# Will this change to a Trainium2 kernel pass its check?

The kernel runs 4 model parts in a row (lintf, samvit, mingru, tinystar) on the 8 cores of one Trainium2 chip. It is written with Tile and Bass and kept as a source tree under src/, which a build step joins into one file. The check builds it, runs it in the instruction-level simulator with the race detector on, and compares the outputs with a reference. The source before the change passes.

## The change

~~~diff
--- a/src/mingru/windows.py
+++ b/src/mingru/windows.py
@@ -26,5 +26,5 @@
     turned = bf16(p.bank[3])[:, 0 : 4 * N].rearrange("p (k r) -> p k r", k=4)
     piece = p.dve.after(m).tensor_copy(t("m.piece"), turned[:, :, 0 : C.SENT])
     low.free, twin.free, high.free, p.bank[3].free = y, s, c, piece
-    return piece, c
+    return piece
 
--- a/src/schedule.py
+++ b/src/schedule.py
@@ -65,12 +65,13 @@
             p.stream.through("s.down1", after=heads.here)
             s_mlp.early(p, mT)
             part = s_mlp.stage(p, heads)
+            exchange.to_first(p, "y0", [(p.gathered["y0"], t("l.pair")[:, 1, :])], None)
             halves = exchange.scatter(p, "halves", t("s.halves"), t("s.part"), part, "R (m S j) c -> S (R m j) c", m=4, j=4)
             p.stream.through("m.gate", after=halves.here)
         with p.section("mingru"):
             p.act.engine.preload_act_table(FN.Silu)
             ahead(p)
-            piece, y1 = m_windows.stage(p, None)
+            piece = m_windows.stage(p, None)
             pieces = exchange.gather(p, "pieces", t("m.pieces"), t("m.piece").rearrange("p k r -> p (k r)"), piece)
             p.stream.through("m.up", after=pieces.here)
             t_keys.turn(p, range(0, 12), (4, 5, 6, 7), t_keys.double(p))
@@ -81,12 +82,11 @@
             m_mlp.early(p)
             warm.spin(p, 1, 12)
             m_mlp.stage(p, trail)
-            exchange.to_first(p, "outs", [(p.gathered["y0"], t("l.pair")[:, 1, :]), (p.gathered["y1"], t("m.y1"))], y1)
         with p.section("tinystar"):
             t_query.prepare(p)
             p.stream.through("t.vn")
             q, k, v = t_query.stage(p)
-            exchange.gather(p, "y2", p.gathered["y2"], t("m.y2"), None)
+            exchange.to_first(p, "y1y2", [(p.gathered["y1"], t("m.y1")), (p.gathered["y2"], t("m.y2"))], None)
             mT = t_attend.stage(p, q, k, v)
             h2 = t_mlp.project(p, mT)
             h2s = exchange.gather(p, "h2s", t("t.h2s"), t("t.h2T").rearrange("p k r -> p (k r)"), h2)
~~~

## Review

The diff moves the copies of y0 and y1 to other points of the schedule, sends y2 at its old point by to_first in place of gather, and passes None where y1 was passed. Where is exchange.to_first defined, which callers does it have, and where do l.pair, m.y1, m.y2 and gathered occur in src/?

~~~text
$ grep -rnE 'to_first|l\.pair|m\.y1|m\.y2|gathered' src
src/tinystar/query.py:32:    x = t("m.y2")[:B, :]
src/tinystar/residual.py:13:        for a, b in ((t("m.y2")[:B, cols], t("ident")[:B, :B]), bias):
src/samvit/attend.py:23:    m = p.dve.tensor_copy(t("s.x"), t("l.pair")[:, bass.ds(side, 1), :])
src/schedule.py:44:        p.gathered = slots.gathered(p)
src/schedule.py:56:            rows = exchange.swap(p, "rows", t("l.pair")[:, 0, :], t("l.pair")[:, 1, :], y)
src/schedule.py:84:            exchange.to_first(p, "outs", [(p.gathered["y0"], t("l.pair")[:, 1, :]), (p.gathered["y1"], t("m.y1"))], y1)
src/schedule.py:89:            exchange.gather(p, "y2", p.gathered["y2"], t("m.y2"), None)
src/schedule.py:96:            outputs.by_rank(p, p.outs[0], p.gathered["y0"])
src/schedule.py:97:            outputs.by_fours(p, p.outs[1], p.gathered["y1"], 0, 16, 0)
src/schedule.py:98:            outputs.by_fours(p, p.outs[2], p.gathered["y2"], 7, 3, 0)
src/schedule.py:99:            outputs.by_fours(p, p.outs[2], p.gathered["y2"], 0, 7, 3)
src/common/slots.py:5:    ("l.pair", (128, 2, 512), BF16),
src/common/slots.py:15:def gathered(p):
src/common/slots.py:16:    return {n: p.nc.dram_tensor("gathered_" + n, list(s), BF16)[:, :, :] for n, s in OUTPUTS.items()}
src/common/outputs.py:1:def by_rank(p, out, gathered):
src/common/outputs.py:2:    p.nc.sync.dma_start(out=out.rearrange("(r p) f -> p r f", p=128), in_=gathered)
src/common/outputs.py:3:def by_fours(p, out, gathered, first, count, at):
src/common/outputs.py:5:    mine = gathered.rearrange("(m j) r f -> m j r f", j=4)
src/common/exchange.py:42:def to_first(p, name, pieces, ready):
src/common/exchange.py:51:        for gathered, mine in pieces:
src/common/exchange.py:52:            pool.remote_dma(gathered[:, rank, :], mine, remote_sem=arrived, local_sem=sent, pid=first.pnc, routing_id=first.rid, dma_engine_mask=mask)
src/common/exchange.py:58:    for gathered, mine in pieces:
src/common/exchange.py:59:        p.foreign += [(arrived, len(pieces) * TO_FIRST, gathered), (sent, len(pieces) * 16, mine)]
src/mingru/windows.py:18:    y = p.dve.after(a).tensor_copy(t("m.y1")[:, 0:512], low.ap[:N, :])
src/mingru/windows.py:23:    xn = p.dve.after(y, s).scalar_tensor_tensor(t("m.xn"), t("m.y1")[:, 0:512], root, t("m.ga"), ALU.mult, ALU.mult)
src/mingru/windows.py:24:    c = p.act.after(c).copy(t("m.y1")[:, 512:768], high.ap[:N, 0:256])
src/mingru/mlp.py:16:    chain(p, residual(p), [(t("m.order"), t("m.y1")[:, 0:512]), bias_row(p, t("m.rows"), 0, ALL, C.ROWS)], p.bank[RESIDUAL].free, part="first")
src/mingru/mlp.py:45:    return p.dve.after(m).tensor_copy(t("m.y2"), residual(p))
src/mingru/plan.py:25:    *pack("act", 0, (A, T), [("m.y1", (64, 768), BF16)]),
src/mingru/plan.py:45:        ("m.y2", (40, 512), BF16),
src/lintf/mlp.py:34:    return p.dve.after(m).tensor_copy(t("l.pair")[:, 1, :], bank.ap)
~~~

The grep showed to_first at src/common/exchange.py line 42, its single caller line 84 of src/schedule.py, and its parts at lines 51 to 59. Following it into src/common/exchange.py: how do to_first, gather and scatter treat the ready argument, which engine and queue do they use, and what do the p.foreign entries of line 59 record?

~~~text
$ cat -n src/common/exchange.py | sed -n '1,62p'
1	from concourse.libnrt import CoreAddress, get_dma_mask_from_physical, logical_to_physical_core_id
2	from concourse.replica_groups import get_cc_xor_peer_info
3	from src.common.isa import GROUP
4	from src.common.lanes import Mark
5	CORES_PER_NODE = 128
6	TO_FIRST = 4 * 16 + 4 * 8
7	class Sent:
8	    def __init__(self, here, there):
9	        self.here, self.there = here, there
10	def _semaphores(p, name):
11	    return [p.tc.alloc_semaphore(f"{name}_{end}", fresh=True) for end in ("in", "out")]
12	def _track(p, arrived, n, dst, sent, m, src):
13	    p.foreign += [(arrived, n, dst), (sent, m, src)]
14	    return Sent(Mark(sent, m), Mark(arrived, n))
15	def flat(marks):
16	    if isinstance(marks, (list, tuple)):
17	        return [m for part in marks for m in flat(part)]
18	    return [] if marks is None else [marks]
19	def _broadcast(p, name, dst, src, ready, **how):
20	    arrived, sent = _semaphores(p, name)
21	    pool, last = p.nc.gpsimd, flat(ready)
22	    p.pool.after(last[:-1])
23	    if not p.entered:
24	        how["bir_kernel_barrier"], p.entered = GROUP, True
25	    trigger = pool.remote_dma_broadcast_einops(dst, src, remote_sem=arrived, local_sem=sent, **how)
26	    if last:
27	        trigger.wait_op(last[-1].sem, last[-1].count, "sem-ge")
28	    return _track(p, arrived, trigger.ins.remote_sem_inc(), dst, sent, pool.remote_dma_broadcast_local_sem_inc, src)
29	def gather(p, name, every, mine, ready):
30	    return _broadcast(p, name, every, mine, ready, repeat="R p f -> S p R f")
31	def scatter(p, name, out, mine, ready, pattern="R p S f -> S p R f", **sizes):
32	    return _broadcast(p, name, out, mine, ready, rearrange=pattern, sizes=sizes or None)
33	def swap(p, name, theirs, mine, ready):
34	    arrived, sent = _semaphores(p, name)
35	    pool = p.nc.gpsimd
36	    for arm in pool.switch_core_id(n=CORES_PER_NODE):
37	        peer = get_cc_xor_peer_info(arm.logical, 4)
38	        pool.wait_ge(ready.sem, ready.count)
39	        pool.remote_dma(theirs, mine, remote_sem=arrived, local_sem=sent, pid=peer.peer_pid, routing_id=peer.peer_routing_id, dma_engine_mask=peer.peer_dma_mask)
40	    n = bin(peer.peer_dma_mask).count("1")
41	    return _track(p, arrived, n, theirs, sent, n, mine)
42	def to_first(p, name, pieces, ready):
43	    arrived, sent = _semaphores(p, name)
44	    pool = p.nc.gpsimd
45	    for arm in pool.switch_core_id(n=CORES_PER_NODE):
46	        rank = arm.logical % 8
47	        here, there = (logical_to_physical_core_id(k) for k in (arm.logical, arm.logical - rank))
48	        first, mask = CoreAddress.from_physical(there), get_dma_mask_from_physical(here, there)
49	        for m in flat(ready):
50	            pool.wait_ge(m.sem, m.count)
51	        for gathered, mine in pieces:
52	            pool.remote_dma(gathered[:, rank, :], mine, remote_sem=arrived, local_sem=sent, pid=first.pnc, routing_id=first.rid, dma_engine_mask=mask)
53	        own = len(pieces) * bin(mask).count("1")
54	        if rank:
55	            pool.nop().then_inc(arrived, len(pieces) * TO_FIRST)
56	        if own < len(pieces) * 16:
57	            pool.nop().then_inc(sent, len(pieces) * 16 - own)
58	    for gathered, mine in pieces:
59	        p.foreign += [(arrived, len(pieces) * TO_FIRST, gathered), (sent, len(pieces) * 16, mine)]
~~~

Lines 42 to 59 of exchange.py showed that ready=None leaves out the pool.wait_ge of line 50, so no explicit wait stands before remote_dma, and that p.foreign collects the arrived and sent counts. The p object comes with every one of these routines. How does the program object hold p.foreign?

~~~text
$ cat -n src/common/program.py | sed -n '1,70p'
1	from contextlib import contextmanager
2	from src.common.arena import Arena
3	from src.common.lanes import EPOCH, Lane
4	from src.common.stream import Stream
5	class Bank:
6	    def __init__(self, ap):
7	        self.ap, self.free = ap, None
8	class Program:
9	    def __init__(self, tc, ins, outs, plan, stack):
10	        self.tc, self.nc = tc, tc.nc
11	        nc = tc.nc
12	        self.ins = {k: v[tuple(slice(None) for _ in v.shape)] for k, v in ins.items()}
13	        self.outs = [v[:, :] for v in outs]
14	        engines = dict(pe=nc.tensor, act=nc.scalar, dve=nc.vector, pool=nc.gpsimd)
15	        self.lanes = {k: Lane(k, e, tc.alloc_semaphore("lane_" + k)) for k, e in engines.items()}
16	        self.pe, self.act, self.dve, self.pool = (self.lanes[k] for k in engines)
17	        self.arena = Arena(tc, plan, stack)
18	        self.pairs = self.arena.pairs
19	        self.bank = [Bank(self.pairs[i // 2][:, i % 2, :]) for i in range(8)]
20	        self.stream = Stream(self)
21	        self.entered = False
22	    def t(self, name):
23	        return self.arena.ap(name)
24	    @contextmanager
25	    def section(self, name):
26	        done = {}
27	        EPOCH[0] += 1
28	        with self.tc.tile_critical(name=name, done=done):
29	            for lane in self.lanes.values():
30	                lane.begin()
31	            for bank in self.bank:
32	                bank.free = None
33	            self.stream.begin()
34	            self.finished, self.foreign = {}, []
35	            yield
36	            self.stream.finish(done)
37	            for sem, count, ap in self.foreign:
38	                done.setdefault((sem, count), []).append(whole(ap))
39	            for lane in self.lanes.values():
40	                assert lane.covered, f"{name}: the last instructions of {lane.name} raise nothing"
41	                if lane.count:
42	                    late = [whole(a) for n, a in lane.touched.items() if n not in self.finished]
43	                    done.setdefault((lane.sem, lane.count), []).extend(late)
44	            for tensor, mark in self.finished.values():
45	                done.setdefault((mark.sem, mark.count), []).append(tensor)
46	    def finish(self, ap, mark):
47	        self.finished[ap.tensor.name] = (whole(ap), mark)
48	def whole(ap):
49	    t = ap.tensor
50	    return t[tuple(slice(None) for _ in t.shape)]
~~~

Lines 24 to 45 of program.py showed that section resets p.foreign at its start and hands its counts to done of that section's tile_critical, so a transfer is tied to its own section. The diff moves transfers between sections of src/schedule.py. Which sections hold the new and old transfer points, and what stands around each on the Pool engine's order?

~~~text
$ cat -n src/schedule.py | sed -n '28,104p'
28	def fill(p, core):
29	    first, second = s_loads.batches(p, core)
30	    m_own, m_late = m_loads.batches(p)
31	    vec, kn, vn, t_first, t_late = t_loads.batches(p, core)
32	    for batches in (first, second, m_own[1:], [kn], m_own[:1], [vec], m_late, t_first, [vn], t_late):
33	        p.stream.add(batches)
34	def ahead(p):
35	    m_scan.ahead(p)
36	    t_query.ahead(p)
37	    p.dve.tensor_scalar(p.t("t.eighth"), p.t("t.rows")[0:2, :], 0.125, None, ALU.mult)
38	def run(tc, ins, outs):
39	    with ExitStack() as stack, tc.manual_schedule():
40	        p = Program(tc, ins, outs, PLAN, stack)
41	        t, nc = p.t, p.nc
42	        p.stream.add(l_loads.batches(p))
43	        side = nc.vector.snap(nc.vector.partition_id() // 4)
44	        p.gathered = slots.gathered(p)
45	        with p.section("lintf"):
46	            p.stream.through("l.rows2")
47	            core = nc.sync.partition_id()
48	            fill(p, core)
49	            consts.make(p)
50	            nc.gpsimd.remote_dma_hostgen_rebase()
51	            k, mine = l_attend.stage(p)
52	            states = exchange.gather(p, "states", t("l.states"), t("l.mine").rearrange("p j f -> p (j f)"), mine)
53	            p.stream.through("s.rows", after=states.here)
54	            y = l_mlp.stage(p, l_mix.stage(p, k, states))
55	            warm.spin(p, 0, 10)
56	            rows = exchange.swap(p, "rows", t("l.pair")[:, 0, :], t("l.pair")[:, 1, :], y)
57	            p.stream.through("s.far", after=rows.here)
58	        with p.section("samvit"):
59	            s_attend.ahead(p)
60	            s_attend.prepare(p)
61	            qk, v = s_attend.stage(p, side)
62	            m_windows.prepare(p)
63	            mT = s_scores.stage(p, qk, v)
64	            heads = exchange.swap(p, "heads", t("s.other"), t("s.mT").rearrange("p j r -> p (j r)"), mT)
65	            p.stream.through("s.down1", after=heads.here)
66	            s_mlp.early(p, mT)
67	            part = s_mlp.stage(p, heads)
68	            halves = exchange.scatter(p, "halves", t("s.halves"), t("s.part"), part, "R (m S j) c -> S (R m j) c", m=4, j=4)
69	            p.stream.through("m.gate", after=halves.here)
70	        with p.section("mingru"):
71	            p.act.engine.preload_act_table(FN.Silu)
72	            ahead(p)
73	            piece, y1 = m_windows.stage(p, None)
74	            pieces = exchange.gather(p, "pieces", t("m.pieces"), t("m.piece").rearrange("p k r -> p (k r)"), piece)
75	            p.stream.through("m.up", after=pieces.here)
76	            t_keys.turn(p, range(0, 12), (4, 5, 6, 7), t_keys.double(p))
77	            warm.spin(p, 1, 7)
78	            g = m_scan.stage(p, pieces)
79	            trail = exchange.scatter(p, "trail", t("m.gT"), t("m.g"), g)
80	            p.stream.through("m.down", after=trail.here)
81	            m_mlp.early(p)
82	            warm.spin(p, 1, 12)
83	            m_mlp.stage(p, trail)
84	            exchange.to_first(p, "outs", [(p.gathered["y0"], t("l.pair")[:, 1, :]), (p.gathered["y1"], t("m.y1"))], y1)
85	        with p.section("tinystar"):
86	            t_query.prepare(p)
87	            p.stream.through("t.vn")
88	            q, k, v = t_query.stage(p)
89	            exchange.gather(p, "y2", p.gathered["y2"], t("m.y2"), None)
90	            mT = t_attend.stage(p, q, k, v)
91	            h2 = t_mlp.project(p, mT)
92	            h2s = exchange.gather(p, "h2s", t("t.h2s"), t("t.h2T").rearrange("p k r -> p (k r)"), h2)
93	            warm.spin(p, 6, 12)
94	            p.stream.hold(h2s.here)
95	        with tc.If(core == 0):
96	            outputs.by_rank(p, p.outs[0], p.gathered["y0"])
97	            outputs.by_fours(p, p.outs[1], p.gathered["y1"], 0, 16, 0)
98	            outputs.by_fours(p, p.outs[2], p.gathered["y2"], 7, 3, 0)
99	            outputs.by_fours(p, p.outs[2], p.gathered["y2"], 0, 7, 3)
100	        with p.section("tinystar_mlp"):
101	            shares = exchange.scatter(p, "shares", t("t.shares"), t("t.part"), t_mlp.stage(p, h2s), "R p (S c) -> S p R c")
102	            exchange.gather(p, "all", t("t.all"), t("t.y"), t_total.stage(p, shares))
103	        nc.scalar.dma_start(out=p.outs[3], in_=t("t.all").rearrange("p s c -> p (s c)"))
~~~

The schedule with the diff has y0 leaving in samvit before halves, y1 leaving in tinystar after t_query.stage. Hazards to settle: memory of m.y1 reused while y1 is being sent; l.pair overwritten; pool reading m.y1 or m.y2 without a wait. The first grep placed m.y1 at src/mingru/plan.py line 25. What phases and offsets do m.y1 and m.y2 hold there?

~~~text
$ cat -n src/mingru/plan.py | sed -n '1,60p'
1	from src.common.arena import pack
2	from src.common.isa import BF16, F32
3	FIRST, A, G, M, T = "l_attend", "m_scan", "m_gates", "m_mlp", "t_attend"
4	PLAN = [
5	    *pack("const", 8608, (FIRST, M), [
6	        ("m.vec", (2, 128), BF16),
7	        ("m.cols", (128, 3), F32),
8	        ("m.rows", (1, 512), BF16),
9	        ("m.ga", (64, 512), BF16),
10	        ("m.gm", (40, 512), BF16),
11	        ("m.fold", (128, 64), BF16),
12	        ("m.order", (64, 40), BF16),
13	    ]),
14	    *pack("w3", 0, (FIRST, M), [
15	        ("m.wy", (128, 4, 128), BF16),
16	        ("m.wu", (128, 4, 128), BF16),
17	        ("m.wf", (128, 4, 128), BF16),
18	        ("m.wo", (128, 8, 512), BF16),
19	    ]),
20	    *pack("w1", 0, ("s_attend", M), [
21	        ("m.gate", (128, 4, 1536), BF16),
22	        ("m.up", (128, 4, 1536), BF16),
23	        ("m.down", (128, 12, 512), BF16),
24	    ]),
25	    *pack("act", 0, (A, T), [("m.y1", (64, 768), BF16)]),
26	    *pack("act", 2048, (A, M), [
27	        ("m.total", (64, 2), F32),
28	        ("m.junk", (64, 512), BF16),
29	        ("m.xn", (64, 512), BF16),
30	        ("m.piece", (128, 4, 48), BF16),
31	    ]),
32	    *pack("act", 5120, (A, M), [
33	        ("m.th", (128, 320), F32),
34	        ("m.keep", (128, 320), F32),
35	        ("m.feed", (128, 320), F32),
36	        ("m.trail", (128, 320), F32),
37	        ("m.side", (128, 320), F32),
38	        ("m.g", (128, 8, 40), BF16),
39	    ]),
40	    *pack("act", 12288, (A, T), [
41	        ("m.xn2", (40, 512), BF16),
42	        ("m.h2T", (128, 4, 40), BF16),
43	        ("m.sg", (128, 12, 40), F32),
44	        ("m.hid", (128, 12, 40), BF16),
45	        ("m.y2", (40, 512), BF16),
46	        ("m.yT", (128, 2, 4, 40), BF16),
47	    ]),
48	]
~~~

Lines 25 and 40 to 47 of src/mingru/plan.py place m.y1 at act offset 0 and m.y2 in the pack at 12288, both with phases m_scan to t_attend. The phase name t_attend points to the tinystar plan. Which tiles of src/tinystar/plan.py lie on the act region from t_attend or before, and at what offsets?

~~~text
$ cat -n src/tinystar/plan.py | sed -n '1,60p'
1	from src.common.arena import pack
2	from src.common.isa import BF16, F32
3	FIRST, A, M, S = "l_attend", "t_attend", "t_mlp", "t_sum"
4	PLAN = [
5	    *pack("const", 12192, (FIRST, S), [
6	        ("t.wide", (4, 768), BF16),
7	        ("t.tall", (9, 128), BF16),
8	        ("t.cols", (128, 58), F32),
9	        ("t.rows", (4, 768), BF16),
10	        ("t.eighth", (2, 768), BF16),
11	        ("t.pick", (12, 96), F32),
12	        ("t.sel", (12, 96), BF16),
13	        ("t.swap", (128, 128), BF16),
14	    ]),
15	    *pack("w4", 0, (FIRST, A), [
16	        ("t.kn", (128, 12, 6, 64), BF16),
17	        ("t.vn", (128, 12, 6, 64), BF16),
18	        ("t.kT", (128, 12, 3, 128), BF16),
19	    ]),
20	    *pack("w1", 36864, ("s_attend", A), [
21	        ("t.wq", (128, 6, 768), BF16),
22	        ("t.wk", (128, 6, 2, 64), BF16),
23	        ("t.wv", (128, 6, 64), BF16),
24	    ]),
25	    *pack("w2", 20480, ("m_scan", S), [
26	        ("t.wo", (128, 6, 768), BF16),
27	        ("t.up", (128, 6, 384), BF16),
28	        ("t.down", (128, 3, 768), BF16),
29	    ]),
30	    *pack("act", 2048, (A, S), [
31	        ("t.xn", (12, 768), BF16),
32	        ("t.hT", (128, 6, 12), BF16),
33	        ("t.hf", (128, 6, 12), F32),
34	        ("t.qT", (128, 6, 12), BF16),
35	        ("t.qq", (128, 12, 32), BF16),
36	        ("t.yT", (128, 6, 12), BF16),
37	        ("t.vnew", (12, 64), BF16),
38	        ("t.top", (128, 3), F32),
39	        ("t.tot", (128, 3, 2), F32),
40	        ("t.inv", (128, 3), F32),
41	        ("t.mix", (128, 3, 64), BF16),
42	        ("t.mT", (128, 6, 12), BF16),
43	        ("t.h2T", (128, 6, 12), BF16),
44	        ("t.x1", (12, 768), BF16),
45	        ("t.hid", (128, 3, 96), BF16),
46	    ]),
47	    *pack("w2", 0, (A, S), [
48	        ("t.pr", (128, 3, 2, 384), BF16),
49	        ("t.prT", (128, 3, 6, 128), BF16),
50	    ]),
51	    *pack("w2", 9216, (M, S), [
52	        ("t.part", (96, 768), BF16),
53	        ("t.y", (96, 96), BF16),
54	        ("t.sum", (96, 96), F32),
55	    ]),
56	]
~~~

Lines 30 to 46 of src/tinystar/plan.py put the tinystar act tiles from 2048 on, above m.y1, which by line 25 of the mingru plan ends at 64 rows of 768 times 2 = 1536 bytes, and below 12288. Line 5 of src/common/slots.py names l.pair. Which pack calls and slot entries exist over the whole of src/, and which region holds l.pair?

~~~text
$ grep -rnE 'pack\(|l\.pair|SLOTS|PHASES|^[A-Z, ]+ = .*"[lsmt]_|REGIONS|tile_critical|release|EPOCH|touched|covered|class (Arena|Lane|Mark)' src
src/tinystar/plan.py:3:FIRST, A, M, S = "l_attend", "t_attend", "t_mlp", "t_sum"
src/tinystar/plan.py:5:    *pack("const", 12192, (FIRST, S), [
src/tinystar/plan.py:15:    *pack("w4", 0, (FIRST, A), [
src/tinystar/plan.py:20:    *pack("w1", 36864, ("s_attend", A), [
src/tinystar/plan.py:25:    *pack("w2", 20480, ("m_scan", S), [
src/tinystar/plan.py:30:    *pack("act", 2048, (A, S), [
src/tinystar/plan.py:47:    *pack("w2", 0, (A, S), [
src/tinystar/plan.py:51:    *pack("w2", 9216, (M, S), [
src/samvit/plan.py:3:FIRST, A, M = "l_attend", "s_attend", "s_mlp"
src/samvit/plan.py:5:    *pack("const", 3456, (FIRST, M), [
src/samvit/plan.py:12:    *pack("w2", 0, (FIRST, M), [
src/samvit/plan.py:22:    *pack("act", 0, (A, M), [
src/samvit/plan.py:27:    *pack("act", 4096, (A, M), [
src/samvit/plan.py:37:    *pack("act", 11392, (A, M), [
src/samvit/attend.py:23:    m = p.dve.tensor_copy(t("s.x"), t("l.pair")[:, bass.ds(side, 1), :])
src/schedule.py:56:            rows = exchange.swap(p, "rows", t("l.pair")[:, 0, :], t("l.pair")[:, 1, :], y)
src/schedule.py:84:            exchange.to_first(p, "outs", [(p.gathered["y0"], t("l.pair")[:, 1, :]), (p.gathered["y1"], t("m.y1"))], y1)
src/common/slots.py:3:PLAN = pack("recv", 0, ("l_attend", "t_sum"), [
src/common/slots.py:5:    ("l.pair", (128, 2, 512), BF16),
src/common/arena.py:3:STAGES = ("l_attend", "l_mlp", "s_attend", "s_mlp", "m_scan", "m_gates", "m_mlp", "t_attend", "t_mlp", "t_sum")
src/common/arena.py:18:def pack(region, start, span, items):
src/common/arena.py:34:class Arena:
src/common/lanes.py:1:EPOCH = [0]
src/common/lanes.py:2:class Mark:
src/common/lanes.py:4:        self.sem, self.count, self.epoch = sem, count, EPOCH[0]
src/common/lanes.py:10:class Lane:
src/common/lanes.py:16:        self.count, self.covered, self.seen, self.touched = 0, True, {}, {}
src/common/lanes.py:21:            elif m is not None and m.epoch == EPOCH[0] and self.seen.get(id(m.sem), 0) < m.count:
src/common/lanes.py:28:            if tensor is not None and tensor.name not in self.touched:
src/common/lanes.py:29:                self.touched[tensor.name] = a
src/common/lanes.py:31:        self.covered = marked
src/common/consts.py:3:FIRST, LAST = "l_attend", "t_sum"
src/common/consts.py:4:PLAN = pack("const", 0, (FIRST, LAST), [
src/common/program.py:3:from src.common.lanes import EPOCH, Lane
src/common/program.py:27:        EPOCH[0] += 1
src/common/program.py:28:        with self.tc.tile_critical(name=name, done=done):
src/common/program.py:40:                assert lane.covered, f"{name}: the last instructions of {lane.name} raise nothing"
src/common/program.py:42:                    late = [whole(a) for n, a in lane.touched.items() if n not in self.finished]
src/mingru/plan.py:3:FIRST, A, G, M, T = "l_attend", "m_scan", "m_gates", "m_mlp", "t_attend"
src/mingru/plan.py:5:    *pack("const", 8608, (FIRST, M), [
(52 lines in all)
~~~

Line 3 of src/common/slots.py gives the recv region, with l.pair in it, the span l_attend to t_sum. The grep pointed to class Arena at src/common/arena.py line 34 and pack at line 18. How does the arena turn spans into tiles, does it release m.y1 or l.pair by stage or by section, and how are byte overlaps checked?

~~~text
$ cat -n src/common/arena.py | sed -n '1,70p'
1	from concourse import mybir
2	from src.common.isa import BF16, F32
3	STAGES = ("l_attend", "l_mlp", "s_attend", "s_mlp", "m_scan", "m_gates", "m_mlp", "t_attend", "t_mlp", "t_sum")
4	SIZES = {
5	    "const": 18176,
6	    "w1": 49152,
7	    "w2": 61440,
8	    "w3": 11264,
9	    "w4": 27648,
10	    "recv": 17664,
11	    "act": 22528,
12	}
13	START = {}
14	for _name, _size in SIZES.items():
15	    START[_name] = sum(SIZES[k] for k in START)
16	TOTAL = sum(SIZES.values())
17	WIDTH = {BF16: 2, F32: 4}
18	def pack(region, start, span, items):
19	    out, at = [], start
20	    for name, shape, dtype in items:
21	        free = WIDTH[dtype]
22	        for n in shape[1:]:
23	            free *= n
24	        out.append((name, START[region] + at, free, shape, dtype, (STAGES.index(span[0]), STAGES.index(span[1]))))
25	        at += (free + 31) // 32 * 32
26	    assert at <= SIZES[region], f"{region}: {at} bytes packed, {SIZES[region]} in the region"
27	    return out
28	def check(plan):
29	    assert len({p[0] for p in plan}) == len(plan), "two tensors of one name"
30	    for i, (a, at, n, _, _, span) in enumerate(plan):
31	        for b, bt, m, _, _, other in plan[:i]:
32	            if at < bt + m and bt < at + n and span[0] <= other[1] and other[0] <= span[1]:
33	                raise AssertionError(f"{a} and {b} share bytes in one stage")
34	class Arena:
35	    def __init__(self, tc, plan, stack):
36	        check(plan)
37	        nc = self.nc = tc.nc
38	        base = (nc.sbuf_base + 63) // 64 * 64
39	        pad = base - nc.sbuf_base
40	        stack.enter_context(nc.sbuf_tensor("arena", [128, TOTAL + pad], mybir.dt.uint8))
41	        self.plan = {p[0]: p for p in plan}
42	        self.base, self.placed = base, {}
43	        self.pairs = [stack.enter_context(nc.psum_tensor(f"pair{i}", [128, 2, 512], F32)) for i in range(4)]
44	    def ap(self, name):
45	        if name not in self.placed:
46	            _, at, _, shape, dtype, _ = self.plan[name]
47	            self.placed[name] = self.nc.alloc_sbuf_tensor_at(name, list(shape), dtype, offset=self.base + at)
48	        t = self.placed[name]
49	        return t[tuple(slice(None) for _ in shape_of(t))]
50	def shape_of(t):
51	    return t.shape
~~~

The same grep pointed to class Lane at src/common/lanes.py line 10 with touched at lines 28 and 29, which program.py lines 42 and 43 turn into done entries. Which accesses does a lane record, and would a remote_dma issued on p.nc.gpsimd outside the lane wait for the writers of m.y1, l.pair and m.y2?

~~~text
$ cat -n src/common/lanes.py | sed -n '1,50p'
1	EPOCH = [0]
2	class Mark:
3	    def __init__(self, sem, count):
4	        self.sem, self.count, self.epoch = sem, count, EPOCH[0]
5	class Quiet:
6	    def __init__(self, lane):
7	        self.lane = lane
8	    def __getattr__(self, op):
9	        return lambda *args, **how: self.lane.issue(op, False, args, how)
10	class Lane:
11	    def __init__(self, name, engine, sem):
12	        self.name, self.engine, self.sem = name, engine, sem
13	        self.quiet = Quiet(self)
14	        self.begin()
15	    def begin(self):
16	        self.count, self.covered, self.seen, self.touched = 0, True, {}, {}
17	    def after(self, *marks):
18	        for m in marks:
19	            if isinstance(m, (list, tuple)):
20	                self.after(*m)
21	            elif m is not None and m.epoch == EPOCH[0] and self.seen.get(id(m.sem), 0) < m.count:
22	                self.engine.wait_ge(m.sem, m.count)
23	                self.seen[id(m.sem)] = m.count
24	        return self
25	    def issue(self, op, marked, args, how):
26	        for a in (*args, *how.values()):
27	            tensor = getattr(a, "tensor", None)
28	            if tensor is not None and tensor.name not in self.touched:
29	                self.touched[tensor.name] = a
30	        inst = getattr(self.engine, op)(*args, **how)
31	        self.covered = marked
32	        if not marked:
33	            return None
34	        inst.then_inc(self.sem, 1)
35	        self.count += 1
36	        return Mark(self.sem, self.count)
37	    def __getattr__(self, op):
38	        return lambda *args, **how: self.issue(op, True, args, how)
~~~

Arena tiles are raw tensors at fixed offsets, so no slot is released; Lane.issue records each tensor it touches, while remote_dma on p.nc.gpsimd carries no lane wait. Whether Tile adds one remains open, as does the increment count for 40 rows of m.y2 in remote_dma. Where does the library define tile_critical and remote_dma?

~~~text
$ grep -rnE 'def (remote_dma|tile_critical|_?remote_dma_[a-z_]*|_?[a-z_]*critical[a-z_]*|switch_core_id)\b|dma_engine_mask.*(%|count|split)|(%|//).*(num_engines|n_engines|engine_count)' lib/concourse
(library or docs, not printed)
~~~

The grep pointed to lib/concourse/tile_rust.pyi line 849 for tile_critical, line 847 for wait_critical_data_deps, and bass_core_rust.pyi line 242 for remote_dma. Since ready is None at both new transfer points, does tile_critical make the Pool engine wait for data from earlier sections, and how does done attach counts to tensors?

~~~text
$ cat -n lib/concourse/tile_rust.pyi | sed -n '840,915p'
(library or docs, not printed)
~~~

The stub gives the signature of tile_critical and its done mapping from semaphore and count to access patterns, but not its wait rule, so that question stays open. Do the pages in docs/ say how critical sections wait for earlier data, also inside Switch arms, and how remote_dma counts its semaphore for a dma_engine_mask and a partition count such as 40?

~~~text
$ grep -rnE 'critical|done=|dma_engine_mask|engine_mask|remote_sem|remote_dma\b' docs
(library or docs, not printed)
~~~

The docs answered the wait question: with done, Tile has a body instruction wait for what earlier code did with the tensors it accesses, and an engine's waits for what stands behind its first branch in the body come ahead of that branch, so Switch arms are covered. They did not show how remote_dma counts for 40 rows; that stays open. Does the changed kernel pass the check?

## Verdict

1. The change sends y0 in samvit (one piece, no explicit wait) and y1 with y2 in tinystar (two pieces, no explicit wait); y2 formerly went out by gather.
2. y0: before, it left in mingru. Now the Pool engine has already executed pool.wait_ge(y) in the lintf swap (exchange.py 38), y being the DVE write of l.pair[:, 1, :] (lintf/mlp.py 34). l.pair lies in recv from l_attend to t_sum (slots.py 3), so check in arena.py refuses any overlap. Closed.
3. y1: before, the mark of the Act copy guarded the columns 512 to 768 of m.y1 that it writes. The DVE and Act writes (windows.py 18, 24) are recorded in touched and enter done (program.py 41-43); per the docs, what Pool has to wait for behind its first branch in tinystar is waited for ahead of it. m.y2 (mlp.py 45) is covered likewise. Closed.
4. Memory: m.y1 ends at 1536. Tinystar's act pack starts at 2048 and, padded to 32 bytes per tile, ends at 8160, below the pack at 12288 that holds m.y2. Closed.
5. Counts: arrived scales with len(pieces) times 96, sent with len(pieces) times 16, with nops filling both (exchange.py 53-59). Names differ, semaphores are fresh. Output reads on core 0 depend on gathered tensors in done.
6. Open and weightiest: whether remote_dma accepts 40 rows of m.y2 over 16 or 8 engines with one increment per engine; likely it does.
7. No wait on a later increment was seen, so a deadlock is unlikely.

Forecast: passes.

## The check

~~~text
tile_stack_lintf_samvit_mingru_tinystar.py: 46 modules, 1575 lines
Relative error of output 0 in the simulator: 2.730e-03
Relative error of output 1 in the simulator: 4.127e-03
Relative error of output 2 in the simulator: 5.179e-03
Relative error of output 3 in the simulator: 6.184e-03
1 passed
~~~

## What the pass rests on

The check passed with errors between 2.730e-03 and 6.184e-03, which also settles that 40 rows are accepted by remote_dma. The ready=None send of y1 and y2 stands behind the section boundary before tinystar, so a send ahead of that boundary is the next try. The grep for pack( named src/samvit/plan.py as a neighbour by region act: which tile occupies the bytes of m.y2 before mingru?

~~~text
$ cat -n src/samvit/plan.py | sed -n '1,55p'
1	from src.common.arena import pack
2	from src.common.isa import BF16, F32
3	FIRST, A, M = "l_attend", "s_attend", "s_mlp"
4	PLAN = [
5	    *pack("const", 3456, (FIRST, M), [
6	        ("s.wide", (4, 768), BF16),
7	        ("s.tall", (18, 128), BF16),
8	        ("s.cols", (128, 66), F32),
9	        ("s.rows", (3, 768), BF16),
10	        ("s.half", (3, 768), BF16),
11	    ]),
12	    *pack("w2", 0, (FIRST, M), [
13	        ("s.wq", (128, 6, 384), BF16),
14	        ("s.wk", (128, 6, 384), BF16),
15	        ("s.wv", (128, 6, 384), BF16),
16	        ("s.own", (128, 3, 768), BF16),
17	        ("s.far", (128, 3, 768), BF16),
18	        ("s.up", (128, 6, 1536), BF16),
19	        ("s.down", (128, 12, 768), BF16),
20	        ("s.hank", (128, 6, 128), BF16),
21	    ]),
22	    *pack("act", 0, (A, M), [
23	        ("s.x", (128, 1, 512), BF16),
24	        ("s.xn", (128, 768), BF16),
25	        ("s.mT", (128, 3, 128), BF16),
26	    ]),
27	    *pack("act", 4096, (A, M), [
28	        ("s.hT", (128, 6, 128), BF16),
29	        ("s.qT", (128, 3, 128), BF16),
30	        ("s.kT", (128, 3, 128), BF16),
31	        ("s.v", (128, 6, 64), BF16),
32	        ("s.top", (128, 2, 3), F32),
33	        ("s.sum", (128, 2, 3), F32),
34	        ("s.pr", (128, 2, 3, 128), BF16),
35	        ("s.prT", (128, 2, 3, 128), BF16),
36	    ]),
37	    *pack("act", 11392, (A, M), [
38	        ("s.xh", (128, 768), F32),
39	        ("s.h2T", (128, 6, 128), BF16),
40	        ("s.hid", (128, 12, 128), BF16),
41	        ("s.part", (128, 768), BF16),
42	    ]),
43	]
~~~

Lines 37 to 41 put s.hid of samvit at act offset 11392 plus 3072 plus 1536 = 16000, 3072 bytes long, so m.y2 at 12288 plus 1024 plus 320 plus 1920 plus 960 = 16512 lies in it. Following m_mlp.stage from src/schedule.py line 83: which waits precede the write of m.y2 at line 45, and is Pool used there?

~~~text
$ cat -n src/mingru/mlp.py | sed -n '1,46p'
1	from src.common.isa import ALU, FN
2	from src.common.mm import bias_row, chain
3	from src.common.norm import mean_square
4	from src.common.turn import bf16, turn
5	from src.common.thin import add_rows, turned_product
6	from src.common.vectors import FOUR
7	from src.common.warm import spin
8	from src.mingru import config as C
9	ALL = slice(0, 512)
10	RESIDUAL = 7
11	RING = ((1, 2), (3, 4), (5, 6))
12	def residual(p):
13	    return p.bank[RESIDUAL].ap[: C.ROWS, :]
14	def early(p):
15	    t = p.t
16	    chain(p, residual(p), [(t("m.order"), t("m.y1")[:, 0:512]), bias_row(p, t("m.rows"), 0, ALL, C.ROWS)], p.bank[RESIDUAL].free, part="first")
17	def onto(p, n, mark, bank, free=None):
18	    src, dst = p.bank[bank].ap[:, 0 : 4 * C.ROWS].rearrange("p (k r) -> p k r", k=4), p.t("m.yT")[:, n, :, :]
19	    m = p.bank[bank].free = p.dve.after(mark).tensor_copy(dst, src)
20	    outs = [residual(p)[:, j * 128 : j * 128 + 128] for j in range(4)]
21	    return add_rows(p, outs, dst, [m, free])
22	def stage(p, trail):
23	    t, rows = p.t, C.ROWS
24	    steps = [(r, t("m.gT")[:, r, :]) for r in range(8)]
25	    x1 = onto(p, 0, turned_product(p, p.bank[2], t("m.wo"), steps, rows, 4, trail.there), 2)
26	    spin(p, 1, 6)
27	    root = t("root")[:, 0:1]
28	    m = mean_square(p, residual(p), t("m.xn2"), t("root")[:, 1:2], root, C.EPS, x1)
29	    xn = p.dve.after(m).scalar_tensor_tensor(t("m.xn2"), residual(p), root[:rows, :], t("m.gm"), ALU.mult, ALU.mult)
30	    (m,) = turn(p, t("m.xn2"), (0,), (FOUR,), xn)
31	    h2 = p.dve.after(m).tensor_copy(t("m.h2T"), bf16(p.bank[0])[:, 0 : 4 * rows].rearrange("p (k r) -> p k r", k=4))
32	    p.stream.through("t.wv", after=h2)
33	    hid = []
34	    for c, (gb, ub) in enumerate(RING):
35	        for b, w in ((gb, t("m.gate")), (ub, t("m.up"))):
36	            for n in range(4):
37	                j = 4 * c + n
38	                m = chain(p, p.bank[b].ap[:, n * rows : n * rows + rows], [(w[:, k, j * 128 : j * 128 + 128], t("m.h2T")[:, k, :]) for k in range(4)], [h2, p.stream.mark("m.gate", "m.up"), p.bank[b].free])
39	            if b == gb:
40	                view = lambda bank: bank.ap[:, 0 : 4 * rows].rearrange("p (n r) -> p n r", n=4)
41	                g = p.act.after(m).activation(t("m.sg")[:, 4 * c : 4 * c + 4, :], view(p.bank[gb]), FN.Silu)
42	        hid.append(p.dve.after(m, g).tensor_tensor(t("m.hid")[:, 4 * c : 4 * c + 4, :], view(p.bank[ub]), t("m.sg")[:, 4 * c : 4 * c + 4, :], ALU.mult))
43	    steps = [(j, t("m.hid")[:, j, :], hid[j // 4], p.stream.mark("m.down")) for j in range(12)]
44	    m = onto(p, 1, turned_product(p, p.bank[0], t("m.down"), steps, rows, 4), 0, xn)
45	    return p.dve.after(m).tensor_copy(t("m.y2"), residual(p))
~~~

Line 79 of src/schedule.py has Pool trigger trail before m_mlp.stage. Which Pool lane instructions and gpsimd uses exist over src/, so that it is seen whether Pool waits for anything later than trail within mingru?

~~~text
$ grep -rnE 'p\.pool|gpsimd|\.pool\b' src
src/tinystar/query.py:9:    t, pool = p.t, p.pool
src/tinystar/query.py:16:    pool, t = p.pool, p.t
src/schedule.py:50:            nc.gpsimd.remote_dma_hostgen_rebase()
src/common/norm.py:8:    return p.pool.after(m).tensor_tensor(root[:rows, :], root[:rows, :], p.t("half")[:rows, :], ALU.pow)
src/common/norm.py:23:    return p.pool.after(m).tensor_tensor(root[:rows, :], root[:rows, :], p.t("half")[:rows, :], ALU.pow)
src/common/consts.py:13:    pool, ident, flip = p.pool, p.t("ident"), p.t("flip")
src/common/exchange.py:21:    pool, last = p.nc.gpsimd, flat(ready)
src/common/exchange.py:22:    p.pool.after(last[:-1])
src/common/exchange.py:35:    pool = p.nc.gpsimd
src/common/exchange.py:44:    pool = p.nc.gpsimd
src/common/program.py:14:        engines = dict(pe=nc.tensor, act=nc.scalar, dve=nc.vector, pool=nc.gpsimd)
src/common/program.py:16:        self.pe, self.act, self.dve, self.pool = (self.lanes[k] for k in engines)
src/mingru/windows.py:9:    p.pool.tensor_tensor(t("m.fold"), ident[:, 0:64], ident[:, 64:128], ALU.add)
src/mingru/windows.py:10:    p.pool.tensor_copy(t("m.order")[:, 0 : C.CRIT], ident[:N, C.REST : C.ROWS])
src/mingru/windows.py:11:    p.pool.tensor_copy(t("m.order")[:, C.CRIT : C.ROWS], ident[:N, 0 : C.REST])
src/mingru/windows.py:22:    s = p.pool.after(s).tensor_tensor(root, root, t("half")[:N, :], ALU.pow)
src/mingru/scan.py:8:    p.pool.after(m).tensor_scalar(t("m.cols")[:, 2:3], t("m.cols")[:, 1:2], C.SHIFT, 0.5, ALU.add, ALU.mult)
src/mingru/scan.py:18:    b = p.pool.after(a).tensor_scalar(feed, th, -0.5, 0.5, ALU.mult, ALU.add)
src/lintf/attend.py:27:    ones = p.pool.memset(t("l.v")[:, :, 64:65], 1.0)
~~~

Line 45 of src/mingru/mlp.py writes m.y2 on the vector lane after the last product, and the Pool grep showed the norm.py pow as the Pool work within that stage that could come late, likely ahead of that product. With the send moved before the section boundary and still no wait, does the check report a read of unwritten m.y2?

The section boundary before tinystar is likely what makes ready=None safe: mingru hands the vector and Act lane counts for m.y1 and m.y2 to done, on which a wait of Pool in tinystar can rest. Between two instructions of one section body Tile adds no wait. Moved to the end of mingru, remote_dma is issued once Pool has passed its pow, likely well before DVE copies the residual into m.y2, so the read should find bytes 16512 to 17536 of act still last written through s.hid, a bad read.

~~~diff
--- a/src/schedule.py
+++ b/src/schedule.py
@@ -82,11 +82,11 @@
             m_mlp.early(p)
             warm.spin(p, 1, 12)
             m_mlp.stage(p, trail)
+            exchange.to_first(p, "y1y2", [(p.gathered["y1"], t("m.y1")), (p.gathered["y2"], t("m.y2"))], None)
         with p.section("tinystar"):
             t_query.prepare(p)
             p.stream.through("t.vn")
             q, k, v = t_query.stage(p)
-            exchange.to_first(p, "y1y2", [(p.gathered["y1"], t("m.y1")), (p.gathered["y2"], t("m.y2"))], None)
             mT = t_attend.stage(p, q, k, v)
             h2 = t_mlp.project(p, mT)
             h2s = exchange.gather(p, "h2s", t("t.h2s"), t("t.h2T").rearrange("p k r -> p (k r)"), h2)
~~~

The build should succeed; the simulator likely stops at the remote_dma of m.y2 with a bad read, potentially conflicting with s.hid of samvit or uninitialized. Output comparison is likely not reached.

~~~text
tile_stack_lintf_samvit_mingru_tinystar.py: 46 modules, 1575 lines
E   concourse.bass_interp.WorkerFailure: Worker process crashed during simulation: 1 (exit code 1), 2 (exit code 1), 3 (exit code 1), 4 (exit code 1), 5 (exit code 1), 6 (exit code 1), 7 (exit code 1), 8 (exit code 1)
E   Worker 1 raised RuntimeError: Attempt to read data for sbuf tensor timed_kernel/m.y2_2807 (id: 120) accessed memory that's potentially conflicting with
E     - timed_kernel/s.hid_1714 (debug: Some(OpDebugInfo(OpDebugInfoData { op_name: None, tensorizer_id: None, filename: Some("tile_stack_lintf_samvit_mingru_tinystar.py"), lineno: Some(59), bass_funcname: Some("common_arena__Arena.ap"), kernel_name: Some("test_tile_stack_lintf_samvit_mingru_tinystar:timed_kernel"), 
E    [len(self.mem_ids) = 142]
E   caused by RuntimeError: in instruction I-2832: OpDebugInfo(OpDebugInfoData { op_name: None, tensorizer_id: None, filename: Some("tile_stack_lintf_samvit_mingru_tinystar.py"), lineno: Some(287), bass_funcname: Some("common_exchange__to_first"), kernel_name: Some("test_tile_stack_lintf_samvit_mingru_tinystar:timed_kernel"), 
E   (The other workers' errors are in this exception's `raised`, and on stderr.)
1 failed
~~~

## Why

With ready=None, to_first (src/common/exchange.py) puts no pool.wait_ge before its remote_dma. The last DVE copy of m_mlp.stage writes m.y2 in mingru, and Program.section hands that lane's count to done. By docs/trainium-docs/programming-models/02-tile.md, in a section with done= Tile has a body instruction wait for what preceded the body on its tensors, and puts no wait between two instructions of one body. The change sends m.y2 in tinystar and passed. The probe sent it in mingru: all 8 workers crashed, worker 1's read of m.y2 potentially conflicting with s.hid. The probe crosses both the section boundary and t_query.stage, so the runs do not isolate which protects m.y2.

In these runs, sending m.y2 with ready=None held in tinystar, after t_query.stage, and failed in mingru, directly after the stage that writes it.

Read before the verdict: src/common/exchange.py:1-62, src/common/program.py:1-70, src/schedule.py:28-104, src/mingru/plan.py:1-60, src/tinystar/plan.py:1-60, src/common/arena.py:1-70, src/common/lanes.py:1-50, lib/concourse/tile_rust.pyi:840-915.
